# Will this change to a Trainium2 kernel pass its check?

The kernel runs 3 model parts in a row (pythia1b, helium, granmoe) on the 8 cores of one Trainium2 chip. It is written with Tile and Bass and kept as a source tree under src/, which a build step joins into one file. The check builds it, runs it in the instruction-level simulator with the race detector on, and compares the outputs with a reference. The source before the change passes.

## The change

~~~diff
--- a/src/pythia1b/mlp.py
+++ b/src/pythia1b/mlp.py
@@ -31,13 +31,8 @@
         cols = w.rearrange("p (i q j) -> p i j q", i=8, j=2)[:, i, j, :]
         last = k.pe.matmul(out, cols, moving, start=n == 0, stop=n == len(parts) - 1)
     return k.done("pe", last)
-def keep_part(k, d, send, bank, filled):
-    out = k.a.f32(bank, P, HALF)
-    if d % 2:
-        k.hold(k.dve, filled)
-        kept = k.done("dve", k.dve.tensor_copy(k.a[send][:, d, :], out))
-    else:
-        k.hold(k.act, filled)
-        kept = k.done("act", k.act.copy(k.a[send][:, d, :], out))
-    k.release(bank, kept)
+def keep_part(k, d, send, bank, filled, name):
+    engine, copy = (k.dve, k.dve.tensor_copy) if name == "dve" else (k.act, k.act.copy)
+    k.hold(engine, filled)
+    k.release(bank, k.done(name, copy(k.a[send][:, d, :], k.a.f32(bank, P, HALF))))
 
--- a/src/pythia1b/prompt.py
+++ b/src/pythia1b/prompt.py
@@ -63,7 +63,7 @@
     steps = prepare.fold_weights(k)
     for d in range(16):
         bank = 4 + d % 4
-        mlp.keep_part(k, d, "send_b", bank, mlp.down(k, d, 1, bank))
+        mlp.keep_part(k, d, "send_b", bank, mlp.down(k, d, 1, bank), ("act", "dve")[d % 2])
         if d > 1:
             for _ in range(1 + d % 2):
                 next(steps, None)
--- a/src/pythia1b/second.py
+++ b/src/pythia1b/second.py
@@ -9,8 +9,8 @@
     transposed = [prepare.transpose_keys(k, group, bank) for group, bank in enumerate(KEY_BANKS)]
     for group, bank in enumerate(KEY_BANKS):
         prepare.keep_keys(k, group, bank, transposed[group])
-EARLY = range(4)
-LATE = range(4, HID_TILES)
+EARLY = range(3)
+LATE = range(3, HID_TILES)
 def up_first_half(k, tiles):
     for f in tiles:
         mlp.gelu(k, f, 0, f % 4, mlp.up(k, f, 0, f % 4))
@@ -23,7 +23,7 @@
             k.hold(k.dve, arrival(k, "y"))
             first = len(k.h_in_ready)
             k.h_in_ready += [norm.scale_input(k, n) for n in range(first, first + 5)]
-        mlp.keep_part(k, d, "send_a", bank, mlp.down(k, d, 0, bank))
+        mlp.keep_part(k, d, "send_a", bank, mlp.down(k, d, 0, bank), "dve" if d > 10 and d % 2 else "act")
     k.parts_a = (k.now("act"), k.now("dve"))
     k.down_a_done = k.now("pe")
 
~~~

## Review

The diff moves the engine choice of keep_part into its callers and shifts the EARLY and LATE split from 4 to 3 in second.py. This look opens src/pythia1b/second.py, the file of two hunks, to find out where EARLY and LATE are consumed and what stands around the keep_part loop and k.parts_a.

~~~text
$ cat -n src/pythia1b/second.py | sed -n '1,60p'
1	from src.common.exchange import arrival
2	from src.granmoe import prepare
3	from src.helium import norm
4	from src.pythia1b import mlp
5	from src.pythia1b.config import HID_TILES
6	KEY_BANKS = (4, 5, 6, 7)
7	def turn_keys(k):
8	    k.hold(k.dve, k.now("dve"))
9	    transposed = [prepare.transpose_keys(k, group, bank) for group, bank in enumerate(KEY_BANKS)]
10	    for group, bank in enumerate(KEY_BANKS):
11	        prepare.keep_keys(k, group, bank, transposed[group])
12	EARLY = range(4)
13	LATE = range(4, HID_TILES)
14	def up_first_half(k, tiles):
15	    for f in tiles:
16	        mlp.gelu(k, f, 0, f % 4, mlp.up(k, f, 0, f % 4))
17	    k.up_done = k.now("pe")
18	def down_first_half(k):
19	    k.h_in_ready = []
20	    for d in range(16):
21	        bank = d % 4
22	        if d in (13, 15):
23	            k.hold(k.dve, arrival(k, "y"))
24	            first = len(k.h_in_ready)
25	            k.h_in_ready += [norm.scale_input(k, n) for n in range(first, first + 5)]
26	        mlp.keep_part(k, d, "send_a", bank, mlp.down(k, d, 0, bank))
27	    k.parts_a = (k.now("act"), k.now("dve"))
28	    k.down_a_done = k.now("pe")
~~~

Lines 12-28 show that up_first_half consumes a tile range with banks f % 4, that keep_part follows mlp.down on banks d % 4, and that parts_a records both engines at line 27. Since those lines call mlp.up, gelu, down and keep_part, this look asks what each waits for and what it releases.

~~~text
$ cat -n src/pythia1b/mlp.py | sed -n '1,50p'
1	from src.common.kit import ACT
2	from src.common.shapes import HALF, P, TILES, by_tile
3	from src.pythia1b.config import HID_TILES, LANES
4	from src.pythia1b.plan import B_UP
5	def tokens_of(half):
6	    return slice(half * HALF, (half + 1) * HALF)
7	def up(k, f, half, bank):
8	    w = by_tile(k.a["w_up"], LANES)
9	    k.bank(bank)
10	    out = k.a.f32(bank, P, HALF)
11	    for d in range(TILES):
12	        k.hold(k.pe, k.loaded[f"w_up{d // 4}"], k.h_m_ready[d])
13	        cols = w[:, d, :].rearrange("p (q g) -> p g q", g=HID_TILES)[:, f, :]
14	        last = k.pe.matmul(out, cols, k.a["h_m"][:, d, tokens_of(half)], start=d == 0, stop=d == TILES - 1)
15	    return k.done("pe", last)
16	def gelu(k, f, half, bank, filled):
17	    k.hold(k.act, filled)
18	    out, bias = k.a.f32(bank, P, HALF), k.a["bias"][:, B_UP + f : B_UP + f + 1]
19	    hid = k.a["hid"][:, f, tokens_of(half)]
20	    k.hid_ready[half, f] = k.done("act", k.act.activation(hid, out, ACT.Gelu_apprx_tanh, bias=bias, scale=1.0))
21	    k.release(bank, k.hid_ready[half, f])
22	def down(k, d, half, bank):
23	    i, j = divmod(d, 2)
24	    k.bank(bank)
25	    out = k.a.f32(bank, P, HALF)
26	    parts = [("w_o", k.mixed, k.a["w_o"][:, e, :], k.a["mix_t"][:, e, tokens_of(half)]) for e in range(2)]
27	    for f in range(HID_TILES):
28	        parts.append((f"w_down{f // 2}", k.hid_ready[half, f], k.a["w_down"][:, f, :], k.a["hid"][:, f, tokens_of(half)]))
29	    for n, (name, ready, w, moving) in enumerate(parts):
30	        k.hold(k.pe, k.loaded[name], ready)
31	        cols = w.rearrange("p (i q j) -> p i j q", i=8, j=2)[:, i, j, :]
32	        last = k.pe.matmul(out, cols, moving, start=n == 0, stop=n == len(parts) - 1)
33	    return k.done("pe", last)
34	def keep_part(k, d, send, bank, filled):
35	    out = k.a.f32(bank, P, HALF)
36	    if d % 2:
37	        k.hold(k.dve, filled)
38	        kept = k.done("dve", k.dve.tensor_copy(k.a[send][:, d, :], out))
39	    else:
40	        k.hold(k.act, filled)
41	        kept = k.done("act", k.act.copy(k.a[send][:, d, :], out))
42	    k.release(bank, kept)
~~~

The lines showed gelu on act, up holding k.loaded and k.h_m_ready, down holding hid_ready per tile, and releases through k.release at lines 21 and 42. From parts_a, send_a and EARLY in the diff, this look asks where the whole source uses those names and who waits for the parts.

~~~text
$ grep -rnE 'parts_a|parts_b|send_a|send_b|EARLY|LATE\b|up_first_half|down_first_half|up_done|down_a_done|h_in_ready|keep_part|turn_keys|def (bank|release|hold|done|now|arrival)\b' src
src/schedule.py:19:        section.finish("w_o w_down", k.down_a_done)
src/schedule.py:20:        section.finish("x w_v w_q w_k h_a h_m", k.up_done)
src/schedule.py:21:        section.finish("w_gate", k.gate_up_done)
src/schedule.py:54:    second.up_first_half(k, second.EARLY)
src/schedule.py:56:    exchange.scatter_parts(k, "part_b", "send_b", "recv_b", *k.parts_b)
src/schedule.py:57:    second.turn_keys(k)
src/schedule.py:63:    second.up_first_half(k, second.LATE)
src/schedule.py:64:    k.stream.feed(up[2:] + h_load.down(k), arrival(k, "y"), exchange.sent(k, "y"), k.up_done)
src/schedule.py:65:    second.down_first_half(k)
src/schedule.py:66:    exchange.scatter_parts(k, "part_a", "send_a", "recv_a", *k.parts_a)
src/schedule.py:71:    exchange.signal(k, "gated", k.gate_up_done)
src/common/kit.py:21:    def hold(self, engine, *marks):
src/common/kit.py:23:    def done(self, engine, inst):
src/common/kit.py:29:    def now(self, engine):
src/common/kit.py:31:    def bank(self, number):
src/common/kit.py:34:    def release(self, number, *marks):
src/common/order.py:14:    def now(self):
src/common/order.py:63:def hold(k, engine, marks):
src/common/exchange.py:42:def arrival(k, name):
src/pythia1b/mlp.py:34:def keep_part(k, d, send, bank, filled):
src/pythia1b/plan.py:23:    ("send_b", "act", 21504, (P, TILES, HALF), BF16, "down_b", "fold"),
src/pythia1b/plan.py:25:    ("send_a", "act", 6144, (P, TILES, HALF), BF16, "down_a", "gate_up"),
src/pythia1b/prompt.py:66:        mlp.keep_part(k, d, "send_b", bank, mlp.down(k, d, 1, bank))
src/pythia1b/prompt.py:70:    k.parts_b = (k.now("act"), k.now("dve"))
src/pythia1b/second.py:7:def turn_keys(k):
src/pythia1b/second.py:12:EARLY = range(4)
src/pythia1b/second.py:13:LATE = range(4, HID_TILES)
src/pythia1b/second.py:14:def up_first_half(k, tiles):
src/pythia1b/second.py:17:    k.up_done = k.now("pe")
src/pythia1b/second.py:18:def down_first_half(k):
src/pythia1b/second.py:19:    k.h_in_ready = []
src/pythia1b/second.py:24:            first = len(k.h_in_ready)
src/pythia1b/second.py:25:            k.h_in_ready += [norm.scale_input(k, n) for n in range(first, first + 5)]
src/pythia1b/second.py:26:        mlp.keep_part(k, d, "send_a", bank, mlp.down(k, d, 0, bank))
src/pythia1b/second.py:27:    k.parts_a = (k.now("act"), k.now("dve"))
src/pythia1b/second.py:28:    k.down_a_done = k.now("pe")
src/helium/down.py:15:def keep_part(k, d, bank, filled, name):
src/helium/body.py:9:    k.h_in_ready += [norm.scale_input(k, d) for d in range(len(k.h_in_ready), 16)]
src/helium/body.py:23:    k.gate_up_done = k.now("pe")
src/helium/body.py:30:        down.keep_part(k, d, 4 + d % 4, down.product(k, d, 4 + d % 4, range(6, 7) if d < 2 else range(7)), "act")
(42 lines in all)
~~~

The list shows parts_a consumed at src/schedule.py:66, parts_b at line 56, and EARLY and LATE at lines 54 and 63, with scatter_parts and turn_keys between them. This look asks what stands between the two halves and which loads or frees hang on up_done and down_a_done at lines 19-20.

~~~text
$ cat -n src/schedule.py | sed -n '14,76p'
14	        prepare.constants(k)
15	    with k.open("stack") as section:
16	        layer_one(k)
17	        layer_two(k)
18	        layer_three(k)
19	        section.finish("w_o w_down", k.down_a_done)
20	        section.finish("x w_v w_q w_k h_a h_m", k.up_done)
21	        section.finish("w_gate", k.gate_up_done)
22	        store.rows_landed(k, section, "rows_b", "rows_b", exchange.sent(k, "part_h1"))
23	        section.finish("rows_a", k.piece_a[1])
24	    store.prompt_rows(k, 1, "rows_b")
25	    with k.open("rows") as section:
26	        store.rows_landed(k, section, "rows_a", "rows_a")
27	    store.prompt_rows(k, 0, "rows_a")
28	    with k.open("final"):
29	        g_finish.fold(k, 1)
30	        exchange.all_sent(k)
31	    store.decoded(k)
32	    for n in range(2):
33	        with k.open(f"last{n}") as section:
34	            store.rows_landed(k, section, f"rows_h{n}", f"rows_h{n}")
35	        store.helium_rows(k, n)
36	def layer_one(k):
37	    x = load.prompt(k)
38	    k.stream.load(k.act, *x[1])
39	    k.stream.feed([x[0], x[2]])
40	    vectors.load_rows(k)
41	    projections = load.projections(k)
42	    k.stream.feed(projections[:1], k.loaded["x0"])
43	    k.stream.feed(projections[1:2], k.loaded["x1"])
44	    k.stream.feed(projections[2:] + load.up(k) + load.out(k))
45	    vectors.load_rest(k)
46	    k.stream.feed(g_load.projections(k) + g_load.past(k, "k_past", "k_past"))
47	    prompt.front(k)
48	    prompt.projections(k)
49	    up = h_load.up_low(k) + h_load.up_high(k)
50	    k.stream.feed(h_load.gate(k) + up[:1], k.k_filled)
51	    prompt.attention_and_up(k)
52	    k.hold(k.pool, k.softmax_done)
53	    project.clear(k)
54	    second.up_first_half(k, second.EARLY)
55	    prompt.down_second_half(k)
56	    exchange.scatter_parts(k, "part_b", "send_b", "recv_b", *k.parts_b)
57	    second.turn_keys(k)
58	    exchange.signal(k, "turned", k.keys_read)
59	    k.stream.feed(up[1:2], arrival(k, "part_b"), exchange.sent(k, "part_b"))
60	    prepare.repeat_keys(k)
61	    k.folded_b = finish.fold(k, 1, "b", 4)
62	    exchange.gather(k, "y", exchange.flat(k.a["own_b"]), k.a["recv_y"], k.folded_b, arrival(k, "turned"))
63	    second.up_first_half(k, second.LATE)
64	    k.stream.feed(up[2:] + h_load.down(k), arrival(k, "y"), exchange.sent(k, "y"), k.up_done)
65	    second.down_first_half(k)
66	    exchange.scatter_parts(k, "part_a", "send_a", "recv_a", *k.parts_a)
67	    k.stream.feed(g_load.past(k, "v_past", "v_stage") + g_load.output(k), arrival(k, "part_a"), exchange.sent(k, "part_a"))
68	def layer_two(k):
69	    h_body.gate_and_up(k)
70	    exchange.to_root(k, [exchange.rows_job(k, "rows_b", "piece_b", "rows_b", k.piece_b[1], arrival(k, "part_a"))])
71	    exchange.signal(k, "gated", k.gate_up_done)
72	    h_body.down_first(k)
73	    exchange.gather(k, "x", k.a["send_x"], k.a["recv_x"], k.shared, k.parts_cleared)
74	    h_body.down_lane(k, 0)
75	    exchange.scatter_lane(k, "part_h0", "send_h", 0, "recv_h0", *k.parts_h, arrival(k, "gated"))
76	    k.values_made = [prepare.sort_values(k, engine, lane) for engine, lane in (("dve", 0), ("dve", 1), ("act", 2))]
~~~

The same list shows hold, done, now, bank and release at src/common/kit.py:21-34 and send_a at offset 6144 of src/pythia1b/plan.py. From those definitions, this look asks how a mark is made, and whether a bank hold covers the PSUM reuse when the engine of keep_part changes.

~~~text
$ cat -n src/common/kit.py | sed -n '1,50p'
1	from concourse import mybir
2	from src.common.order import ENGINES, Bank, Count, Section, hold
3	from src.common.stream import Stream
4	ALU = mybir.AluOpType
5	ACT = mybir.ActivationFunctionType
6	class Kit:
7	    def __init__(self, tc, arena, ins, outs):
8	        self.tc, self.nc, self.a, self.ins, self.outs = tc, tc.nc, arena, ins, outs
9	        self.pe, self.act, self.dve = tc.nc.tensor, tc.nc.scalar, tc.nc.vector
10	        self.pool, self.sp = tc.nc.gpsimd, tc.nc.sync
11	        self.counts = {name: Count(self, "count_" + name) for name in ENGINES}
12	        self.banks = [Bank(b) for b in range(8)]
13	        self.section, self.seen = None, {}
14	        self.stream = Stream(self)
15	        self.small = {name: Count(self, "small_" + name, step=16) for name in ("rows", "trig", "rest")}
16	        self.loaded, self.ports = {}, {}
17	    def all_counts(self):
18	        return [*self.counts.values(), *self.stream.slots, *self.small.values()]
19	    def open(self, name, ends=("pe", "act", "dve")):
20	        return Section(self, name, ends)
21	    def hold(self, engine, *marks):
22	        hold(self, engine, marks)
23	    def done(self, engine, inst):
24	        return self.counts[engine].mark(inst)
25	    def settle(self, engine, inst):
26	        mark = self.done(engine, inst)
27	        self.hold(getattr(self, engine), mark)
28	        return mark
29	    def now(self, engine):
30	        return self.counts[engine].now()
31	    def bank(self, number):
32	        self.hold(self.pe, *self.banks[number].free)
33	        self.banks[number].free = ()
34	    def release(self, number, *marks):
35	        self.banks[number].free += marks
~~~

Lines 54-66 show LATE follows scatter_parts, turn_keys, repeat_keys and the fold, and kit.py lines 31-35 show banks guarded by marks on pe whichever engine copies. Since odd send_a parts 1, 3, 5, 7 and 9 move to act, this look asks who shares the bytes of send_a and hid in the plan printed by the grep.

~~~text
$ cat -n src/pythia1b/plan.py | sed -n '1,60p'
1	from src.common.arena import BF16, F32
2	from src.common.shapes import HALF, OWN, P, T, TILES
3	BUFFERS = [
4	    ("x", "w1", 0, (P, 3, 2048), BF16, "front", "front"),
5	    ("w_v", "w1", 12288, (P, 2, 2048), BF16, "front", "qk"),
6	    ("w_q", "w1", 20480, (P, 2, 2048), BF16, "front", "qk"),
7	    ("w_k", "w1", 28672, (P, 2, 2048), BF16, "front", "qk"),
8	    ("h_a", "w1", 36864, (P, TILES, T), BF16, "front", "qk"),
9	    ("h_m", "w1", 49152, (P, TILES, T), BF16, "front", "up"),
10	    ("w_up", "w2", 0, (P, 2, 8192), BF16, "front", "up"),
11	    ("w_o", "w3", 0, (P, 2, 2048), BF16, "front", "down_a"),
12	    ("w_down", "w3", 8192, (P, 8, 2048), BF16, "front", "down_a"),
13	    ("hid", "act", 0, (P, 8, T), BF16, "attend", "down_a"),
14	    ("q_t", "act", 6144, (P, 2, T), BF16, "qk", "attend"),
15	    ("k_t", "act", 7680, (P, 2, T), BF16, "qk", "attend"),
16	    ("junk", "act", 12288, (P, 2048), BF16, "front", "front"),
17	    ("v_r", "act", 13824, (P, 3, OWN), BF16, "qk", "attend"),
18	    ("probs", "act", 11520, (P, 3, T), BF16, "attend", "attend"),
19	    ("probs_t", "act", 9216, (P, 3, T), BF16, "attend", "attend"),
20	    ("mix_t", "act", 15360, (P, 2, T), BF16, "attend", "down_a"),
21	    ("rope_tab", "act", 16896, (64, 2, T), BF16, "front", "attend"),
22	    ("rope_tmp", "act", 18432, (64, 2, T), F32, "qk", "attend"),
23	    ("send_b", "act", 21504, (P, TILES, HALF), BF16, "down_b", "fold"),
24	    ("recv_b", "act", 27648, (P, 8, 2 * HALF), BF16, "down_b", "fold"),
25	    ("send_a", "act", 6144, (P, TILES, HALF), BF16, "down_a", "gate_up"),
26	    ("recv_a", "act", 33792, (P, 8, 2 * HALF), BF16, "down_b", "gate_up"),
27	    ("own_b", "act", 12288, (P, 2, HALF), BF16, "fold", "hdown"),
28	    ("own_a", "act", 13440, (P, 2, HALF), BF16, "fold", "gate_up"),
29	    ("fold_tmp", "act", 20480, (P, HALF), F32, "fold", "gate_up"),
30	    ("recv_y", "act", 39936, (P, 8, 2 * HALF), BF16, "down_b", "decode"),
31	    ("piece_b", "act", 16896, (96, 2, OWN), BF16, "fold", "gate_up"),
32	    ("piece_a", "act", 17920, (96, 2, OWN), BF16, "fold", "gate_up"),
33	    ("x_own", "act", 66176, (96, 4, OWN), BF16, "front", "gate_up"),
34	    ("rows_b", "w3", 0, (96, 2, 2048), BF16, "fold", "gate_up"),
35	    ("rows_a", "w3", 8192, (96, 2, 2048), BF16, "fold", "gate_up"),
36	    ("gains", "const", 0, (P, 88), F32, "front", "final"),
37	    ("rows_ln", "const", 4096, (9, 1024), BF16, "front", "front"),
38	    ("rows_rms", "const", 6144, (15, OWN), BF16, "front", "front"),
39	    ("rows_qk", "const", 6656, (2, OWN), BF16, "front", "front"),
40	    ("bias", "const", 928, (P, 20), F32, "front", "final"),
41	    ("stats", "const", 1024, (P, 2, 4, 6), F32, "front", "front"),
42	    ("moments", "const", 1312, (P, 2, 2), F32, "front", "front"),
43	    ("norm_scale", "const", 1344, (P, 3), F32, "front", "front"),
44	    ("act_sums", "const", 1376, (P, 4), F32, "front", "front"),
45	    ("row_max", "const", 1408, (P, 3, 2), F32, "front", "attend"),
46	    ("row_sum", "const", 1440, (P, 3, 2), F32, "front", "attend"),
47	    ("trig_raw", "const", 1472, (P, 3, 2, 32), BF16, "front", "front"),
48	]
49	GAIN_A, BIAS_A, GAIN_M, BIAS_M, GAIN_H, GAIN_G = 0, 16, 32, 48, 64, 80
50	B_Q, B_K, B_V, B_O, B_DOWN, B_UP, B_OUT = 0, 2, 4, 6, 8, 10, 18
~~~

The plan shows send_a at act 6144 after q_t, k_t, probs_t and part of probs, which end at attend, with hid at act 0 below and h_m and w_up ending at up. The region names at lines 4-47 lead to the question which other buffers are placed in act, w1, w2 or w3 with phases near up and down_a.

~~~text
$ grep -rnE '^ +\("[a-z0-9_]+", "(act|w[0-9]|const|[a-z0-9]+)", [0-9]+, |PHASES|"attend", "up"|"down_b",? *"' src/helium
src/helium/plan.py:5:    ("w_gate", "w1", 0, (P, 8, 2 * HIDDEN), BF16, "attend", "gate_up"),
src/helium/plan.py:6:    ("h_up_lo", "w1", 28160, (P, 5, 2 * HIDDEN), BF16, "attend", "gate_up"),
src/helium/plan.py:7:    ("h_up_hi", "w1", 49152, (P, 3, 2 * HIDDEN), BF16, "down_a", "gate_up"),
src/helium/plan.py:8:    ("h_down", "w2", 0, (P, 7, 2048), BF16, "down_a", "hdown"),
src/helium/plan.py:9:    ("h_sq", "act", 21504, (P, 8, 2, HALF), BF16, "gate_up", "gate_up"),
src/helium/plan.py:10:    ("h_in", "act", 27648, (P, TILES, HALF), BF16, "gate_up", "gate_up"),
src/helium/plan.py:11:    ("h_hid", "act", 0, (P, 7, HALF), BF16, "gate_up", "hdown"),
src/helium/plan.py:12:    ("h_root", "act", 2688, (P, HALF), F32, "gate_up", "gate_up"),
src/helium/plan.py:13:    ("h_tmp0", "act", 3456, (P, 2, HALF), F32, "gate_up", "gate_up"),
src/helium/plan.py:14:    ("h_tmp1", "act", 68224, (P, 2, HALF), F32, "gate_up", "gate_up"),
src/helium/plan.py:15:    ("send_h", "act", 21504, (P, TILES, HALF), BF16, "hdown", "decode"),
src/helium/plan.py:16:    ("send_x", "act", 69760, (P, 192), BF16, "hdown", "decode"),
src/helium/plan.py:17:    ("recv_h0", "act", 27648, (P, 8, HALF), BF16, "hdown", "decode"),
src/helium/plan.py:18:    ("recv_h1", "act", 30720, (P, 8, HALF), BF16, "hdown", "decode"),
src/helium/plan.py:19:    ("recv_x", "act", 46080, (P, 8, 192), BF16, "hdown", "decode"),
src/helium/plan.py:20:    ("own_h", "act", 6144, (P, 2, HALF), BF16, "hdown", "decode"),
src/helium/plan.py:21:    ("piece_h", "act", 6912, (96, 2, OWN), BF16, "hdown", "decode"),
src/helium/plan.py:22:    ("rows_h0", "w1", 0, (96, 2048), BF16, "hdown", "final"),
src/helium/plan.py:23:    ("rows_h1", "w1", 4096, (96, 2048), BF16, "hdown", "final"),
~~~

The helium plan shows nothing that starts between act 6144 and 21504 before hdown, and h_in at act 27648 over recv_b from the gate_up phase. Since turn_keys of second.py calls granmoe prepare and schedule.py:60 calls prepare.repeat_keys, this look asks where the granmoe buffers lie and which bank calls of prepare it lists.

~~~text
$ grep -rnE '^ +\("[a-z0-9_]+", "(act|w[0-9]|const|[a-z0-9]+)", [0-9]+, |^def |k\.(bank|hold|release|settle)\(|k\.done\(' src/granmoe
src/granmoe/body.py:7:def decode(k):
src/granmoe/body.py:15:    k.hold(k.dve, sent(k, "part_a"))
src/granmoe/project.py:6:def by_group(ap):
src/granmoe/project.py:8:def clear(k):
src/granmoe/project.py:10:    k.cleared = k.settle("pool", k.pool.memset(k.a["g_mix"], 0.0))
src/granmoe/project.py:11:def inputs(k, bank):
src/granmoe/project.py:12:    k.bank(bank)
src/granmoe/project.py:16:    k.hold(k.pe, arrival(k, "x"))
src/granmoe/project.py:20:    k.hold(k.dve, k.done("pe", last), k.cleared)
src/granmoe/project.py:21:    k.x_ready = k.done("dve", k.dve.tensor_copy(x, out.rearrange("p (d t) -> p d t", t=SEQS)))
src/granmoe/project.py:22:    k.release(bank, k.x_ready)
src/granmoe/project.py:23:    k.hold(k.dve, k.x_ready)
src/granmoe/project.py:24:    return k.done("dve", k.dve.tensor_tensor(k.a["g_sq"], x, x, ALU.mult))
src/granmoe/project.py:25:def root(k, bank, squared):
src/granmoe/project.py:26:    k.bank(bank)
src/granmoe/project.py:27:    k.hold(k.pe, squared)
src/granmoe/project.py:31:    k.hold(k.act, k.done("pe", last))
src/granmoe/project.py:33:    k.release(bank, rooted)
src/granmoe/project.py:34:    k.hold(k.dve, rooted)
src/granmoe/project.py:36:    k.settle("dve", k.dve.tensor_tensor(k.a["g_mask"], k.a["parity"], root, ALU.mult))
src/granmoe/project.py:37:def products(k, bank):
src/granmoe/project.py:38:    k.bank(bank)
src/granmoe/project.py:39:    k.hold(k.pe, k.x_ready)
src/granmoe/project.py:44:    return k.done("pe", last)
src/granmoe/project.py:45:def keep(k, bank, projected):
src/granmoe/project.py:47:    k.hold(k.dve, projected)
src/granmoe/project.py:48:    k.q_ready = k.done("dve", k.dve.tensor_tensor(k.a["g_q"], by_group(out[:, 0:2, :]), mask, ALU.mult))
src/granmoe/project.py:49:    k.hold(k.dve, k.keys_repeated)
src/granmoe/project.py:51:    k.settle("dve", k.dve.tensor_tensor(k.a["g_ktmp"], key, mask[:, :, :, 0], ALU.mult))
src/granmoe/project.py:52:    k.key_ready = k.done("dve", k.dve.tensor_tensor(k.a["keys_t"][:, :, PAST], k.a["g_ktmp"][:, :, 0], k.a["g_ktmp"][:, :, 1], ALU.add))
src/granmoe/project.py:53:    k.release(bank, k.done("dve", k.dve.tensor_tensor(k.a["g_v"], out[:, 3, :], k.a["g_root"], ALU.mult)))
src/granmoe/plan.py:6:    ("k_past", "act", 36864, (ROWS, SEQS, LANES * HEAD), BF16, "front", "up"),
src/granmoe/plan.py:7:    ("v_stage", "w3", 28672, (ROWS, SEQS, LANES * HEAD), BF16, "gate_up", "gate_up"),
src/granmoe/plan.py:8:    ("v_past", "w3", 16384, (NEW + 1, LANES, SEQS * HEAD), BF16, "gate_up", "decode"),
src/granmoe/plan.py:9:    ("g_wq", "act", 49152, (P, TILES, 2 * HEAD), BF16, "front", "attend"),
src/granmoe/plan.py:10:    ("g_wk", "act", 51200, (P, TILES, HEAD), BF16, "front", "attend"),
src/granmoe/plan.py:11:    ("g_wv", "act", 52224, (P, TILES, HEAD), BF16, "front", "attend"),
src/granmoe/plan.py:12:    ("f_tmp", "act", 53248, (P, 2, TILES * HEAD), F32, "front", "attend"),
src/granmoe/plan.py:13:    ("g_wo", "w2", 28672, (P, 2, 1024), BF16, "gate_up", "final"),
src/granmoe/plan.py:14:    ("keys_t", "act", 49152, (P, PAIRS, COLUMNS), BF16, "up", "decode"),
(133 lines in all)
~~~

The granmoe plan shows k_past at act 36864 and keys_t at 49152, both above the bytes of send_a, while those lines list no bank call of prepare. Kit.hold calls hold, which kit.py:2 imports with Count from src/common/order.py, so this look asks whether a mark waits for an engine's whole past and whether hold skips waits already seen.

~~~text
$ cat -n src/common/order.py | sed -n '1,80p'
1	from typing import NamedTuple
2	ENGINES = ("pe", "act", "dve", "pool", "sp")
3	class Mark(NamedTuple):
4	    sem: object
5	    value: int
6	    section: str | None
7	class Count:
8	    def __init__(self, k, name, step=1):
9	        self.k, self.sem, self.step, self.value = k, k.tc.alloc_semaphore(name), step, 0
10	    def mark(self, inst):
11	        inst.then_inc(self.sem, self.step)
12	        self.value += self.step
13	        return self.now()
14	    def now(self):
15	        return Mark(self.sem, self.value, self.k.section.name)
16	class Bank:
17	    def __init__(self, number):
18	        self.number, self.free = number, ()
19	class Section:
20	    def __init__(self, k, name, ends):
21	        self.k, self.name, self.ends, self.finished = k, name, ends, {}
22	    def finish(self, names, *marks):
23	        for name in names.split():
24	            self.finished[name] = marks
25	    def __enter__(self):
26	        k = self.k
27	        assert k.section is None
28	        k.section, k.seen = self, {}
29	        for count in k.all_counts():
30	            count.value = 0
31	        for bank in k.banks:
32	            bank.free = ()
33	        k.a.touched.clear()
34	        k.loaded.clear()
35	        self.done = {}
36	        k.tc.no_sync_barrier()
37	        self.critical = k.tc.tile_critical(name=self.name, done=self.done)
38	        self.critical.__enter__()
39	        return self
40	    def __exit__(self, kind, value, trace):
41	        k = self.k
42	        if kind is None:
43	            self.list_done()
44	        k.section = None
45	        stop = self.critical.__exit__(kind, value, trace)
46	        if kind is None:
47	            k.tc.no_sync_barrier()
48	        return stop
49	    def list_done(self):
50	        k = self.k
51	        ends = [k.counts[name].now() for name in self.ends if k.counts[name].value]
52	        lists = {(m.sem, m.value): [] for marks in self.finished.values() for m in marks}
53	        free = {f"bank{b.number}": b.free for b in k.banks}
54	        for name in sorted(k.a.touched):
55	            marks = self.finished.get(name) or free.get(name) or ends
56	            for mark in marks:
57	                assert mark.section == self.name, f"{name}: finished at a mark of section {mark.section}"
58	                lists.setdefault((mark.sem, mark.value), []).append(k.a.whole(name))
59	        for c in k.all_counts():
60	            if c.value:
61	                lists.setdefault((c.sem, c.value), [])
62	        self.done.update(lists)
63	def hold(k, engine, marks):
64	    for mark in marks:
65	        if mark is None:
66	            continue
67	        assert mark.section in (None, k.section.name), f"a mark of section {mark.section} is waited for in {k.section.name}"
68	        key = (id(engine), id(mark.sem))
69	        if k.seen.get(key, 0) < mark.value:
70	            engine.wait_ge(mark.sem, mark.value)
71	            k.seen[key] = mark.value
~~~

Order.py lines 63-71 show that hold passes over None and issues a wait when the mark's value is above the one last recorded for that engine and semaphore; Count.mark raises the value at lines 10-13. The settle of kit.py:25-28 suggests that an engine waits on itself; this look asks who reads recv_b and writes h_in over it, and which act, dve or pool lines touch the attend tenants of send_a.

~~~text
$ grep -rnE 'recv_|"h_in"|def fold\b|def fold\(|def scale_input|folded_b|"(q_t|k_t|probs_t|probs|fold_tmp)"|k\.mixed =|own_\{|"own_|f"own|k\.pool\.[a-z_]+\(' src
src/schedule.py:56:    exchange.scatter_parts(k, "part_b", "send_b", "recv_b", *k.parts_b)
src/schedule.py:61:    k.folded_b = finish.fold(k, 1, "b", 4)
src/schedule.py:62:    exchange.gather(k, "y", exchange.flat(k.a["own_b"]), k.a["recv_y"], k.folded_b, arrival(k, "turned"))
src/schedule.py:66:    exchange.scatter_parts(k, "part_a", "send_a", "recv_a", *k.parts_a)
src/schedule.py:73:    exchange.gather(k, "x", k.a["send_x"], k.a["recv_x"], k.shared, k.parts_cleared)
src/schedule.py:75:    exchange.scatter_lane(k, "part_h0", "send_h", 0, "recv_h0", *k.parts_h, arrival(k, "gated"))
src/schedule.py:79:    exchange.scatter_lane(k, "part_h1", "send_h", 1, "recv_h1", *k.parts_h)
src/schedule.py:80:    k.piece_a = rows_from_tiles(k, "own_a", "piece_a", 3, "act", k.folded_a)
src/schedule.py:84:    z = ("z", [(lambda rank: k.a["recv_z"][:, rank, :], k.a["g_part"])], (k.part_z,))
src/common/consts.py:17:    return k.pool.affine_select(out=ap, in_=ap, pattern=[[-step, ap.shape[-1]]], base=-shift, channel_multiplier=1, compare_op=OPS.not_equal, fill=value)
src/common/vectors.py:45:    k.biases_made = k.done("pool", k.pool.tensor_tensor(bias[:, B_OUT:], bias[:, B_O:B_DOWN], bias[:, B_DOWN : B_DOWN + 2], ALU.add))
src/common/exchange.py:16:    inst = k.pool.remote_dma_broadcast_einops(out, in_, port.arrived, port.sent, **pattern)
src/common/exchange.py:20:    for arm in k.pool.switch_core_id(n=NODE_CORES):
src/common/exchange.py:26:                k.pool.wait_ge(mark.sem, mark.value)
src/common/exchange.py:28:                k.pool.remote_dma(to(rank), source, port.arrived, port.sent, root.pnc, root.rid, mask)
src/common/exchange.py:30:                k.pool.sem_inc(port.arrived, sum(_engines(r) for r in range(CORES)) * len(transfers))
src/common/exchange.py:32:                k.pool.sem_inc(port.sent, (ALL_ENGINES - _engines(rank)) * len(transfers))
src/common/exchange.py:48:    inst = k.pool.remote_sem_update_broadcast(port.arrived, port.sent)
src/pythia1b/project.py:30:        k.q_made[e] = k.done("act", k.act.activation(k.a["q_t"][:, e, :], k.a.f32(Q_BANK + e, P, T), ACT.Identity, bias=bias, scale=1.0))
src/pythia1b/project.py:33:        k.k_made[e] = k.done("dve", k.dve.tensor_scalar(k.a["k_t"][:, e, :], k.a.f32(K_BANK + e, P, T), bias, None, ALU.add))
src/pythia1b/plan.py:14:    ("q_t", "act", 6144, (P, 2, T), BF16, "qk", "attend"),
src/pythia1b/plan.py:15:    ("k_t", "act", 7680, (P, 2, T), BF16, "qk", "attend"),
src/pythia1b/plan.py:18:    ("probs", "act", 11520, (P, 3, T), BF16, "attend", "attend"),
src/pythia1b/plan.py:19:    ("probs_t", "act", 9216, (P, 3, T), BF16, "attend", "attend"),
src/pythia1b/plan.py:24:    ("recv_b", "act", 27648, (P, 8, 2 * HALF), BF16, "down_b", "fold"),
src/pythia1b/plan.py:26:    ("recv_a", "act", 33792, (P, 8, 2 * HALF), BF16, "down_b", "gate_up"),
src/pythia1b/plan.py:27:    ("own_b", "act", 12288, (P, 2, HALF), BF16, "fold", "hdown"),
src/pythia1b/plan.py:28:    ("own_a", "act", 13440, (P, 2, HALF), BF16, "fold", "gate_up"),
src/pythia1b/plan.py:29:    ("fold_tmp", "act", 20480, (P, HALF), F32, "fold", "gate_up"),
src/pythia1b/plan.py:30:    ("recv_y", "act", 39936, (P, 8, 2 * HALF), BF16, "down_b", "decode"),
src/pythia1b/prompt.py:40:    swapped = [rope.swap(k, name, bank, made[0]) for name, bank, made in (("q_t", 2, k.q_made), ("k_t", 3, k.k_made))]
src/pythia1b/prompt.py:41:    for name, bank, mark in (("q_t", 2, swapped[0]), ("k_t", 3, swapped[1])):
src/pythia1b/finish.py:16:def fold(k, half, name, bank):
src/pythia1b/finish.py:19:    return [_fold_lane(k, j, "recv_" + name, "own_" + name, bank, opened) for j in range(2)][-1]
src/pythia1b/finish.py:22:    tmp, bias = k.a["fold_tmp"], k.a["bias"][:, B_OUT + j : B_OUT + j + 1]
src/pythia1b/attend.py:12:        k.pe.matmul(out, k.a["q_t"][:, e, n * P : keys], k.a["k_t"][:, e, :keys], start=e == 0, stop=False)
src/pythia1b/attend.py:17:    top, total, p = k.a["row_max"][:, n, :], k.a["row_sum"][:, n, :], k.a["probs"][:, n, :keys]
src/pythia1b/attend.py:26:    total, p = k.a["row_sum"][:, n, :], k.a["probs"][:, n, :keys]
src/pythia1b/attend.py:35:        last = k.pe.transpose(out[:, n * P : (n + 1) * P], k.a["probs"][:, n, m * P : (m + 1) * P], k.a["ident"])
src/pythia1b/attend.py:37:    copied = k.done("dve", k.dve.tensor_copy(k.a["probs_t"][:, m, m * P :], out[:, m * P :]))
(72 lines in all)
~~~

The grep shows q_t written on act, k_t and probs_t on dve, with pe reading q_t and k_t at attend.py:12; the reader of probs_t and the code that reads the recv_b buffer stay unprinted. Fold begins at finish.py:16, so this look asks which engine reads recv_b and whether those reads are closed before h_in overwrites them, now that early dve copies are gone.

~~~text
$ cat -n src/pythia1b/finish.py | sed -n '1,45p'
1	from concourse import mybir
2	from src.common.exchange import arrival
3	from src.common.kit import ALU
4	from src.common.shapes import HALF, P
5	from src.pythia1b.plan import B_OUT
6	def residual(k, half, bank):
7	    k.bank(bank)
8	    k.hold(k.pe, k.small["rest"].now())
9	    out = k.a.f32(bank, P, 2, HALF)
10	    for j in range(2):
11	        for n in range(2):
12	            x = k.a["x_own"][:, 2 * half + n, :].rearrange("p (q j) -> p j q", j=2)[:, j, :]
13	            tokens = out[:, j, n * 96 : (n + 1) * 96]
14	            last = k.pe.matmul(tokens, x, k.a["ident"][:96, :96], start=j == n == 0, stop=j == n == 1, skip_group_check=True)
15	    return k.done("pe", last)
16	def fold(k, half, name, bank):
17	    opened = residual(k, half, bank)
18	    k.hold(k.dve, arrival(k, "part_" + name))
19	    return [_fold_lane(k, j, "recv_" + name, "own_" + name, bank, opened) for j in range(2)][-1]
20	def _fold_lane(k, j, recv, own, bank, opened):
21	    parts = k.a[recv][:, :, j * HALF : (j + 1) * HALF].rearrange("p r t -> p t r")
22	    tmp, bias = k.a["fold_tmp"], k.a["bias"][:, B_OUT + j : B_OUT + j + 1]
23	    k.hold(k.dve, k.now("dve"))
24	    k.settle("dve", k.dve.tensor_reduce(tmp, parts, axis=mybir.AxisListType.X, op=ALU.add))
25	    k.hold(k.dve, opened)
26	    out = k.a.f32(bank, P, 2, HALF)[:, j, :]
27	    mark = k.done("dve", k.dve.scalar_tensor_tensor(k.a[own][:, j, :], out, bias, tmp, ALU.add, ALU.add))
28	    if j == 1:
29	        k.release(bank, mark)
30	    return mark
~~~

The grep listed no line for scale_input in norm, though second.py:3 and line 25 import and call it from src/helium/norm.py. This look asks on which engine scale_input reads and writes, which tiles it touches, and whether it waits on anything that the removed dve copies of d = 1 to 9 supplied.

~~~text
$ cat -n src/helium/norm.py | sed -n '1,40p'
1	from src.common.kit import ACT, ALU
2	from src.common.norms import inverse_root
3	from src.common.shapes import CORES, HALF, P
4	from src.helium.config import WIDTH
5	from src.pythia1b.plan import GAIN_H
6	def scale_input(k, d):
7	    i, j = divmod(d, 2)
8	    y, gain = k.a["recv_y"][:, i, j * HALF : (j + 1) * HALF], k.a["gains"][:, GAIN_H + d : GAIN_H + d + 1]
9	    return k.done("dve", k.dve.tensor_scalar(k.a["h_in"][:, d, :], y, gain, None, ALU.mult))
10	def squares(k, half):
11	    cores = slice(4 * half, 4 * half + 4)
12	    y = k.a["recv_y"][:, cores, :].rearrange("p r (j t) -> p r j t", j=2)
13	    sq = k.a["h_sq"][:, cores]
14	    k.hold(k.dve, k.done("act", k.act.activation(sq, y, ACT.Square)))
15	    k.squared[half] = k.done("dve", k.dve.tensor_tensor(sq[:, :, 0, :], sq[:, :, 0, :], sq[:, :, 1, :], ALU.add))
16	def root(k, bank):
17	    k.bank(bank)
18	    out = k.a.f32(bank, P, HALF)
19	    for r in range(CORES):
20	        k.hold(k.pe, k.squared[r // 4])
21	        last = k.pe.matmul(out, k.a["ones"], k.a["h_sq"][:, r, 0, :], start=r == 0, stop=r == CORES - 1)
22	    k.hold(k.act, k.done("pe", last))
23	    k.root_ready = inverse_root(k, k.a["h_root"], out, WIDTH, k.a["eps"])
24	    k.release(bank, k.root_ready)
~~~

Finish.py:23-24 settle each recv_b reduction on dve, and scale_input reads recv_y and writes h_in on dve after the wait of second.py:23, so the removed dve copies supplied no needed wait there. What does the check report for the changed kernel, given that the remaining granmoe placements, the bodies of prepare, and the readers of probs_t were not printed?

## Verdict

1. The change moves odd send_a copies d = 1 to 9 from dve to act, and up tile 3 of half 0 from EARLY to LATE; prompt.py keeps its alternation.
2. Old tenants of send_a: q_t, k_t, probs_t and part of probs end at attend (plan.py:14-19). Each copy still holds filled, a mark of pe after k.mixed and hid_ready (mlp.py:26-30). Both engines get the same kind of wait. The probs_t readers were not printed; likely closed.
3. Banks: release takes the act mark and Kit.bank makes pe wait for it (kit.py:31-35). Down d = 15 still waits for the dve copy of d = 11.
4. h_in over recv_b: finish.py:24 settles both reductions on dve; d = 11 still precedes scale_input at d = 13, and the arrival of y is still held. Closed.
5. Scatter of send_a: parts_a carries the current act and dve counts (second.py:27, schedule.py:66), covering moved copies. Closed.
6. Tile 3 later: its inputs h_m and w_up live through up, and tiles 4 to 7 already read them there. The later loads use up_done taken after LATE (schedule.py:63-64). Bank 3 is guarded by Kit.bank; down of half 0 holds hid_ready[0, 3]. Half 1 needs other keys.
7. Order: hold skips waits already met (order.py:63-71); LATE adds no wait on a later event. Granmoe placements and prepare bodies remain partly unread, open but likely harmless. Weightiest risk is step 2; it comes out clean.

Forecast: passes.

## The check

~~~text
tile_stack_pythia1b_helium_granmoe.py: 42 modules, 1434 lines
Relative error of output 0 in the simulator: 4.123e-03
Relative error of output 1 in the simulator: 4.886e-03
Relative error of output 2 in the simulator: 4.886e-03
1 passed
~~~

## What the pass rests on

The check passed the changed kernel, and its output says nothing on the unread granmoe placements, the prepare bodies and the probs_t readers. The moved copies read PSUM through k.a.f32 in keep_part, so this look asks how f32 places a bank view, and whether up and down share one tensor per bank.

~~~text
$ grep -rnE 'def |bank|psum|touched|return ' src/common/arena.py
11:    def __init__(self, name, zone, offset, shape, dtype, first, last):
17:    def clashes(self, other):
19:        return bytes_meet and self.span.start < other.span.stop and other.span.start < self.span.stop
21:    def __init__(self, nc, base, banks, plans):
22:        self.nc, self.base, self.bank = nc, base, banks
31:        self.tensors, self.touched = {}, set()
32:    def __getitem__(self, name):
33:        self.touched.add(name)
34:        return self.whole(name)
35:    def whole(self, name):
36:        if name.startswith("bank"):
37:            return self.bank[int(name[4:])][:, :]
41:        return self.tensors[name][tuple(slice(None) for _ in self.buffers[name].shape)]
42:    def f32(self, bank, parts, *dims):
43:        self.touched.add(f"bank{bank}")
44:        flat = self.bank[bank][:parts, : math.prod(dims)]
45:        return _shaped(flat, dims)
46:    def bf16(self, bank, parts, *dims):
47:        self.touched.add(f"bank{bank}")
49:        flat = self.bank[bank][:parts, : (n + 1) // 2].bitcast(BF16)
50:        return _shaped(flat[:, :n], dims)
51:def _shaped(flat, dims):
53:        return flat
56:    return flat.rearrange(pattern, **dict(zip(names[1:], dims[1:])))
58:def open_arena(nc, plans):
63:        banks = [stack.enter_context(nc.psum_tensor(f"bank{b}", [128, 512], F32)) for b in range(BANKS)]
64:        yield Arena(nc, base, banks, plans)
~~~

Arena lines 42-45 and 63 show one PSUM tensor per bank, so up and down share it, and a copy made too early would still read bytes of its own tensor. This run asks whether the wait on filled before the moved odd copies on act is what orders them after the matmuls of down.

The wait on filled in keep_part makes the copying engine wait for the last matmul of mlp.down into the same bank. The change moves the send_a copies d = 1, 3, 5, 7 and 9 to act, so this wait now has to stand on act. Without it for those copies, act follows d = 0 knowing only that pe finished that part, and reads bank 1 while pe is still writing part 1. The race detector should report a data race between a pe matmul and an act read of PSUM.

~~~diff
--- a/src/pythia1b/mlp.py
+++ b/src/pythia1b/mlp.py
@@ -33,6 +33,7 @@
     return k.done("pe", last)
 def keep_part(k, d, send, bank, filled, name):
     engine, copy = (k.dve, k.dve.tensor_copy) if name == "dve" else (k.act, k.act.copy)
-    k.hold(engine, filled)
+    if name == "dve" or d % 2 == 0:
+        k.hold(engine, filled)
     k.release(bank, k.done(name, copy(k.a[send][:, d, :], k.a.f32(bank, P, HALF))))
 
~~~

Data race: RaceCondition on PSUM bank 1, likely at the copy line of keep_part on act against the matmul of mlp.down on pe for d = 1.

~~~text
tile_stack_pythia1b_helium_granmoe.py: 42 modules, 1435 lines
E   concourse.bass_interp.WorkerRaceCondition: Worker process crashed during simulation: 1 (exit code 1), 2 (exit code 1), 3 (exit code 1), 4 (exit code 1), 5 (exit code 1), 6 (exit code 1), 7 (exit code 1), 8 (exit code 1)
E   Worker 1 raised bass_rust.PsumBankConflict: PSUM bank conflict (core 0): Activation READ(bank1) and the earlier PE WRITE(bank1) both use PSUM bank 1, partitions 0-31, and nothing orders them: the earlier instruction is PE instruction #834 and engine Activation is only synchronized with PE instructions through #829. Two engines may not access one 2048-byte PSUM bank within the same 32-partition quadrant at the same time, reads included and whether or not their bytes overlap (here partitions 0-127 on PE and 0-127 on Activation): the bank is one single-ported RAM per partition and the hardware does not arbitrate. On trn2 the NEFF runs to completion and NRT reports TRAINIUM_NC_ERROR_TYPE_PSUM_COLLISION (NRT_EXEC_COMPLETED_WITH_ERR, code 1004), a colliding read can return corrupted data and a colliding Activation or DVE write is mostly dropped; measured for every pairing of a PE write, an Activation read or write and a DVE read or write in one block, clean across quadrants and across banks. Order the two with a semaphore wait, or put them on different banks. (neuron-cc's scheduler fen
E   Prior Instruction I-1493 :  PE Matmult out=[dt.float32@bank1_set:[[512, 128], [1, 192]]] in=[dt.bfloat16@timed_kernel/hid_837_set+768:[[3072, 128], [1, 192]], dt.bfloat16@timed_kernel/w_down_176_set+4097:[[16384, 128], [2, 128]]] start_tensor_calc=False stop_tensor_calc=False tile_size=(128, 128) tile_position=(0, 0)  layer=timed_kernel
E   Current Instruction I-1499 : ACT TensorCopy out=[dt.bfloat16@timed_kernel/send_a_1487_set+192:[[3072, 128], [1, 192]]] in=[dt.float32@bank1_set:[[512, 128], [1, 192]]]  update:S[count_act]++1 layer=timed_kernel
E   Prior WRITE AP: PhysicalAccessPattern(ap=[[512, 128], [1, 192]], offset=0, dtype=dt.float32, dynamic_ap_info=None, memref='bank1', memsetref='bank1_set', shape_register=None, bass_ap=None)
E   Current READ AP: PhysicalAccessPattern(ap=[[512, 128], [1, 192]], offset=0, dtype=dt.float32, dynamic_ap_info=None, memref='bank1', memsetref='bank1_set', shape_register=None, bass_ap=None)
E   Prior Instruction Traceback:
E     File "test_sim_stack_pythia1b_helium_granmoe.py", line 1161, in test_tile_stack_pythia1b_helium_granmoe
E       _rtest()
E     File "test_sim_stack_pythia1b_helium_granmoe.py", line 867, in test_tile_stack_pythia1b_helium_granmoe
E       _ret = tile_stack_pythia1b_helium_granmoe_kernel(tc, ins, outs)
E     File "src/main.py:23, in tile_stack_pythia1b_helium_granmoe_kernel
E       schedule__run(k)
E     File "src/schedule.py:16, in schedule__run
E       schedule__layer_one(k)
E     File "src/schedule.py:65, in schedule__layer_one
E       pythia1b_second__down_first_half(k)
E     File "src/pythia1b/second.py:26, in pythia1b_second__down_first_half
E       pythia1b_mlp__keep_part(k, d, "send_a", bank, pythia1b_mlp__down(k, d, 0, bank), "dve" if d > 10 and d % 2 else "act")
E     File "src/pythia1b/mlp.py:32, in pythia1b_mlp__down
E       last = k.pe.matmul(out, cols, moving, start=n == 0, stop=n == len(parts) - 1)
E   Current Instruction Traceback:
E     File "test_sim_stack_pythia1b_helium_granmoe.py", line 1161, in test_tile_stack_pythia1b_helium_granmoe
E       _rtest()
E     File "test_sim_stack_pythia1b_helium_granmoe.py", line 867, in test_tile_stack_pythia1b_helium_granmoe
E       _ret = tile_stack_pythia1b_helium_granmoe_kernel(tc, ins, outs)
E     File "src/main.py:23, in tile_stack_pythia1b_helium_granmoe_kernel
E       schedule__run(k)
E     File "src/schedule.py:16, in schedule__run
E       schedule__layer_one(k)
E     File "src/schedule.py:65, in schedule__layer_one
E       pythia1b_second__down_first_half(k)
E     File "src/pythia1b/second.py:26, in pythia1b_second__down_first_half
E       pythia1b_mlp__keep_part(k, d, "send_a", bank, pythia1b_mlp__down(k, d, 0, bank), "dve" if d > 10 and d % 2 else "act")
E     File "src/pythia1b/mlp.py:38, in pythia1b_mlp__keep_part
E       k.release(bank, k.done(name, copy(k.a[send][:, d, :], k.a.f32(bank, common_shapes__P, common_shapes__HALF))))
E   (The other workers' errors are in this exception's `raised`, and on stderr.)
1 failed
~~~

## Why

In src/pythia1b/mlp.py, keep_part makes the engine that copies a part wait for filled, the pe mark that mlp.down returns, before and after the change alike. The send_a parts 1, 3, 5, 7 and 9 now copy on act, and the wait moved with them. With that wait taken off the odd act copies, the run failed with PsumBankConflict in bank 1: act was synchronized with pe only through #829, and nothing ordered its read of part 1 after matmul #834 of mlp.down. No run isolates the moved up tile, the bank releases or parts_a. In both versions that passed, the engine that copied a send_a part waited for the pe mark of that part's matmuls; without the wait on the odd act copies, a copy conflicted with a matmul.

Read before the verdict: src/pythia1b/second.py:1-60, src/pythia1b/mlp.py:1-50, src/schedule.py:14-76, src/common/kit.py:1-50, src/pythia1b/plan.py:1-60, src/common/order.py:1-80, src/pythia1b/finish.py:1-45, src/helium/norm.py:1-40.
